# Will this change to a Trainium2 kernel pass its check?

The kernel runs 3 model parts in a row (tinyllama, hgrn, minicpm2) on the 8 cores of one Trainium2 chip. It is written with Tile and Bass and kept as a source tree under src/, which a build step joins into one file. The check builds it, runs it in the instruction-level simulator with the race detector on, and compares the outputs with a reference. The source before the change passes.

## The change

~~~diff
--- a/src/minicpm2/plan.py
+++ b/src/minicpm2/plan.py
@@ -28,9 +28,9 @@
 LOADS = [
     Load("k_past", "upA", "proj2B", _past("minicpm2_k_past")),
     Load("wq3", "gatesB", "qkv3", by_ktiles(KT, 320, 4, lambda ins: [(at, ins["minicpm2_w_" + x]) for at, x in ((0, "q"), (192, "k"), (256, "v"))])),
-    Load("v_past", "up2", "mix", _past("minicpm2_v_past")),
+    Load("v_past", "tail", "mix", _past("minicpm2_v_past")),
     Load("wp3", "tail", "proj3", rows_192("minicpm2_w_o_own")),
-    Load("wgu3", "tail", "up3", by_ktiles(KT, 960, 1, lambda ins: [(0, ins["minicpm2_w_gate"]), (480, ins["minicpm2_w_up"])])),
+    Load("wgu3", "qkv3", "up3", by_ktiles(KT, 960, 1, lambda ins: [(0, ins["minicpm2_w_gate"]), (480, ins["minicpm2_w_up"])])),
     Load("wd3", "qkv3", "up3", [([120, 4, 1536], _down)]),
 ]
 EXCHANGES = {
--- a/src/schedule.py
+++ b/src/schedule.py
@@ -16,7 +16,7 @@
     ("part1A", "y0gA", "y0g sums A"),
     ("zA", "part1B", "xg2A", "xg2 sums A", "y0gB", "y0g sums B"),
     ("zB", "xg2B", "xg2 sums B", "part2A", "part2T", "x3"),
-    ("y0A", "m", "part2D", "x4", "y0B", "y1A", "y1B", "y2"),
+    ("y0A", "y0B", "part2D", "m", "x4", "y1A", "y1B", "y2"),
 )
 ORDERED = {getattr(mybir.EngineType, e) for e in ("PE", "Activation", "DVE", "Pool", "SP")}
 ANY = tuple(range(7))
@@ -99,37 +99,30 @@
     down, projected = mlp2.down(cx, A, ANY), project2.run(cx, B, 6)
     some(up, 1)
     go(up)
-    cx.stream.hold(some(down, 1))
-    cx.stream.feed("v_past")
-    some(down, 5)
+    some(down, 6)
     some(projected, 1)
     cx.spare = (2, 3)
     some(turning, 4)
     go(projected, down, turning)
     tail, scale = mlp2.up(cx, TAIL, B, ANY, early=True), mlp2.row(cx, B)
     cx.stream.hold(some(tail, 1))
-    cx.stream.feed("wp3", "wgu3")
+    cx.stream.feed("v_past", "wp3")
     go(scale, tail, mlp2.down(cx, TAIL, ANY))
 def minicpm2(cx):
-    body = (unit for stage in (mlp2.up(cx, BODY, B, (0, 1, 2)), mlp2.down(cx, BODY, (0, 1, 2))) for unit in stage)
+    body = (unit for stage in (mlp2.up(cx, BODY, B, (4, 5, 6)), mlp2.down(cx, BODY, (4, 5, 6))) for unit in stage)
     go(finish2.reduce(cx, A, A, 6))
     some(body, 1)
     go(finish2.reduce(cx, TAIL, B, 6))
     some(body, 1)
     asking = qkv3.run(cx)
     cx.stream.hold(some(asking, 1))
-    cx.stream.feed("wd3")
-    some(body, 1)
-    go(asking, finish1.store(cx, A, 6))
+    cx.stream.feed("wgu3", "wd3")
+    some(body, 2)
+    go(asking, finish1.store(cx, A, 6), finish1.store(cx, B, 5))
     scored = scores.run(cx)
     some(scored, 1)
-    some(body, 1)
-    go(scored)
-    go(mix.run(cx))
-    go(body, project3.run(cx))
-    go(finish2.reduce(cx, BODY, B, 2))
-    matmul.keep_warm(cx, 5120, 3)
-    up = mlp3.up(cx)
-    some(up, 1)
-    go(finish1.store(cx, B, 6), finish2.store(cx, A, 2), finish2.store(cx, B, 0), up, mlp3.down(cx), finish3.run(cx))
+    go(body, scored, mix.run(cx))
+    go(finish2.reduce(cx, BODY, B, 2), project3.run(cx), finish2.store(cx, A, 2), finish2.store(cx, B, 0))
+    matmul.keep_warm(cx, 7168, 3)
+    go(mlp3.up(cx), mlp3.down(cx), finish3.run(cx))
 
~~~

## Review

The diff reorders the names in one group in src/schedule.py and changes the second argument of v_past and wgu3 in LOADS. This look starts from the hunk at line 16 of src/schedule.py: what do the names in each group stand for, what does ORDERED do, and how do go and some interleave the units?

~~~text
$ cat -n src/schedule.py | sed -n '1,80p'
1	from concourse import bass, mybir
2	from src.common import arena, consts, matmul, vectors
3	from src.common.chunks import A, B, BODY, TAIL
4	from src.common.ctx import BF16, F32, Ctx
5	from src.common.exchange import Exchange
6	from src.common.stream import Stream
7	from src.common.weave import run as go, some
8	from src.tinyllama import plan as p1, inputs, qkv as qkv1, attention, project as project1, mlp as mlp1, finish as finish1
9	from src.hgrn import plan as p2, gates, scan, project as project2, mlp as mlp2, finish as finish2
10	from src.minicpm2 import plan as p3, cache, qkv as qkv3, scores, mix, project as project3, mlp as mlp3, finish as finish3
11	LOADS = p1.LOADS + p2.LOADS + p3.LOADS
12	BUFFERS = consts.BUFFERS + p1.BUFFERS + p2.BUFFERS + p3.BUFFERS + [b for load in LOADS for b in load.buffers()]
13	EXCHANGES = p1.EXCHANGES | p2.EXCHANGES | p3.EXCHANGES
14	GROUPS = (
15	    ("mixA", "mixB", "xg1A", "xg1B", "xg1 sums A", "xg1 sums B"),
16	    ("part1A", "y0gA", "y0g sums A"),
17	    ("zA", "part1B", "xg2A", "xg2 sums A", "y0gB", "y0g sums B"),
18	    ("zB", "xg2B", "xg2 sums B", "part2A", "part2T", "x3"),
19	    ("y0A", "m", "part2D", "x4", "y0B", "y1A", "y1B", "y2"),
20	)
21	ORDERED = {getattr(mybir.EngineType, e) for e in ("PE", "Activation", "DVE", "Pool", "SP")}
22	ANY = tuple(range(7))
23	def run(tc, ins, outs):
24	    places = arena.solve(BUFFERS)
25	    with tc.tile_pool(name="arena", bufs=1) as sbuf, tc.psum_pool(name="banks", bufs=1) as psum:
26	        cx = Ctx(tc, dict(ins), outs, sbuf, psum, places)
27	        owned = bass.ds((cx.pid % 6) * 256, 256)
28	        for name in ("hgrn_w_o", "minicpm2_w_o"):
29	            cx.ins[name + "_own"] = cx.ins[name][:, owned]
30	        cx.stream = Stream(cx, LOADS)
31	        with tc.manual_schedule(engines=ORDERED):
32	            start(cx)
33	            hgrn(cx, tinyllama(cx))
34	            minicpm2(cx)
35	            cx.exchange.finish()
36	def start(cx):
37	    consts.warm(cx)
38	    consts.identity(cx, "ident", BF16)
39	    consts.identity(cx, "ident32", F32)
40	    inputs.load(cx)
41	    inputs.load_small(cx)
42	    vectors.load(cx)
43	    cx.stream.feed("wo1", "wgu1")
44	    cx.exchange = Exchange(cx, [[(name, EXCHANGES[name]) for name in group] for group in GROUPS])
45	def tinyllama(cx):
46	    qkv1.run(cx)
47	    consts.build(cx)
48	    attention.run(cx, {1: lambda: attention.send(cx, A), 2: lambda: attention.send(cx, B)})
49	    vectors.turn(cx)
50	    gates.prepare(cx)
51	    first, second = project1.run(cx, A, 0), project1.run(cx, B, 1)
52	    some(first, 1)
53	    some(second, 1)
54	    go(first, second)
55	    up, scale = mlp1.up_by_rows(cx, A), mlp1.row(cx, A)
56	    cx.stream.hold(some(up, 1))
57	    cx.stream.feed("wd1", "wg2", "wp2", "wgu2", "k_past")
58	    some(up, 6)
59	    some(scale, 1)
60	    some(up, 3)
61	    go(scale)
62	    some(up, 4)
63	    scale, down = mlp1.row(cx, B), mlp1.down(cx, A, ANY)
64	    some(scale, 1)
65	    go(up)
66	    up = mlp1.up(cx, B, early=True)
67	    some(up, 1)
68	    go(scale)
69	    some(up, 1)
70	    go(down)
71	    return up
72	def hgrn(cx, up):
73	    summed = finish1.reduce(cx, A, 6)
74	    some(up, 2)
75	    some(summed, 1)
76	    some(up, 1)
77	    go(summed)
78	    go(up)
79	    cx.stream.feed("wgu2_rest")
80	    p2.join_ends(cx)
~~~

GROUPS at lines 14 to 20 lists exchanges, not SBUF slots, and line 44 passes them to Exchange; ORDERED at line 21 names five engines, and line 31 passes it to manual_schedule; how go and some interleave was not shown. From line 44: what does the order of names within a group in the Exchange class decide?

~~~text
$ cat -n src/common/exchange.py | sed -n '1,80p'
1	from concourse import mybir
2	from concourse.replica_groups import get_cc_xor_peer_info
3	from src.common.ctx import F32
4	GROUPS = [list(range(8))]
5	ARMS = 256
6	FROM_ALL = "recv3"
7	DRAM = "dram"
8	SLOTS = 64
9	ROWS = "R p f -> S p R f"
10	class Exchange:
11	    def __init__(self, cx, groups):
12	        self.cx, self.groups, self.at, self.todo, self.unread = cx, groups, -1, [], {}
13	        self._open_next()
14	    def _open_next(self):
15	        self.at += 1
16	        if self.at == len(self.groups):
17	            return
18	        cx, group = self.cx, self.groups[self.at]
19	        self.todo = [name for name, _ in group]
20	        self._settle()
21	        landing = [self._landing(*tile) for _, tiles in group for tile in tiles]
22	        slots = SLOTS if self.at == 0 else 2 * len(landing)
23	        self.opening = cx.tc.collective(replica_groups=GROUPS, shared_outs=landing, sems=slots, stream=f"group{self.at % 2}")
24	        self.cc = self.opening.__enter__()
25	        self.free = list(self.cc.sems)
26	    def _landing(self, buffer, chunk, shape, dtype):
27	        cx = self.cx
28	        if buffer != DRAM:
29	            tile = cx.tile(buffer, shape, dtype, chunk)
30	            if buffer == FROM_ALL:
31	                cx.nc.gpsimd.memset(tile[:], 0.0)
32	            return tile[:]
33	        cx.live[DRAM + chunk] = cx.nc.dram_tensor(f"landing_{chunk}", list(shape), dtype)
34	        return cx[DRAM + chunk][:, :, :]
35	    def _sent(self, name):
36	        assert self.todo.pop(0) == name, name
37	        if not self.todo:
38	            self.opening.__exit__(None, None, None)
39	            self._open_next()
40	    def _settle(self, loose=2):
41	        for key in list(self.unread)[: max(len(self.unread) - loose, 0)]:
42	            cc, slot, count, sources = self.unread.pop(key)
43	            cc.wait_inc(slot, count, acquire_for_writing=sources, block_collective=True)
44	    def finish(self):
45	        self._settle(0)
46	    def send(self, name, parts, form="repeat"):
47	        assert self.todo[0] == name, (self.todo, name)
48	        self._settle(3)
49	        cc, arrived, read = self.cc, self.free.pop(), self.free.pop()
50	        total = 0
51	        for dst, src, pattern in parts:
52	            total += cc.remote_dma_broadcast_einops(dst, src, remote_sem=arrived, local_sem=read, **{form: pattern})
53	        cc.wait_inc(arrived, total, acquire=[dst for dst, _, _ in parts])
54	        count = len(parts) * self.cx.nc.gpsimd.remote_dma_broadcast_local_sem_inc
55	        self.unread[name] = (cc, read, count, [src for _, src, _ in parts])
56	        self._sent(name)
57	    def send_192(self, name, full, half, sent_full, sent_half):
58	        self.send(name, [(full, sent_full, ROWS), (half[0:64, 1:9], sent_half, ROWS), (half[64:128, 0:8], sent_half, ROWS)])
59	    def send_words(self, name, dst, src):
60	        self.send(name, [(dst[:].bitcast(F32), src[:].bitcast(F32), ROWS)])
61	    def send_to_rank0(self, name, dst, slot, src):
62	        assert self.todo[0] == name, (self.todo, name)
63	        cx, cc, arrived = self.cx, self.cc, self.free.pop()
64	        for arm in cx.tc.SwitchCoreId([mybir.EngineType.Pool], n=ARMS):
65	            rank = arm.logical % 8
66	            peer = _route(arm, rank, 0)
67	            cc.remote_dma(slot(rank), src, remote_sem=arrived, pid=peer.peer_pid, routing_id=peer.peer_routing_id, dma_engine_mask=peer.peer_dma_mask)
68	            if rank == 0:
69	                engines = sum(bin(_route(arm, r, 0).peer_dma_mask).count("1") for r in range(8))
70	                cc.wait_inc(arrived, engines, acquire=[dst])
71	        self._sent(name)
72	def _route(arm, sender, receiver):
73	    return get_cc_xor_peer_info(arm.logical - arm.logical % 8 + sender, sender ^ receiver, node_id_4=arm.node_id_4)
~~~

GROUPS at lines 14 to 20 names exchanges and line 30 builds Stream from LOADS, while lines 56, 57 and 79 call hold and feed. From line 30: which queue or engine issues a fed load, what does hold do to it, and does the order of LOADS matter?

~~~text
$ cat -n src/common/stream.py | sed -n '1,80p'
1	from concourse import mybir
2	from src.common.ctx import BF16
3	RING = 4
4	class Load:
5	    def __init__(self, name, first, last, pieces):
6	        self.name, self.first, self.last, self.pieces = name, first, last, pieces
7	    def buffers(self):
8	        out = []
9	        for i, (shape, *_) in enumerate(self.pieces):
10	            size = 2
11	            for n in shape[1:]:
12	                size *= n
13	            out.append((f"{self.name}.{i}", size, self.first, self.last))
14	        return out
15	class Stream:
16	    def __init__(self, cx, loads):
17	        self.cx, self.turn, self.gate = cx, 0, None
18	        self.loads = {load.name: load for load in loads}
19	        self.arrived = {load.name: [] for load in loads}
20	        self.ring = [cx.tc.alloc_semaphore(f"weights{i}") for i in range(RING)]
21	    def feed(self, *names, count=None):
22	        for name in names:
23	            todo = self.loads[name].pieces[len(self.arrived[name]) :]
24	            for shape, fill, *prepare in todo[:count]:
25	                self._start(name, shape, fill, *prepare)
26	    def hold(self, instruction):
27	        self.gate = instruction
28	    def _start(self, name, shape, fill, prepare=None):
29	        cx, semaphore = self.cx, self.ring[self.turn % RING]
30	        self.turn += 1
31	        tile = cx.tile(f"{name}.{len(self.arrived[name])}", shape, BF16)
32	        parts = fill(cx.ins, tile)
33	        if prepare is not None:
34	            prepare(cx.nc, tile)
35	        with cx.tc.tile_critical(name="load", done={(semaphore, 16 * len(parts)): [tile]}):
36	            section = cx.tc.active_crit_inst
37	            for dst, src in parts:
38	                cx.nc.sync.dma_start(out=dst, in_=src).then_inc(semaphore, 16)
39	        if self.gate is not None:
40	            how = mybir.DependencyInfo(mybir.DependencyClass.Sync, mybir.DependencyReason.DATA)
41	            cx.tc.add_manual_dep(section, self.gate.ins.name, how, reason="weights held for an exchange")
42	            self.gate = None
43	        self.arrived[name].append(tile)
44	    def ktile(self, name, k, *more):
45	        for tile in [tile for load in (name, *more) for tile in self.arrived[load]]:
46	            if k < tile.shape[1]:
47	                return tile[:, k, :]
48	            k -= tile.shape[1]
49	        raise IndexError((name, k))
50	def by_ktiles(count, columns, chunk, parts):
51	    def piece(k, n):
52	        def fill(ins, t):
53	            out = []
54	            for at, src in parts(ins):
55	                src = src.rearrange("(kt p) n -> p kt n", p=128)[:, k : k + n]
56	                out.append((t[:, :, at : at + src.shape[2]], src))
57	            return out
58	        return [128, n, columns], fill
59	    return [piece(k, min(chunk, count - k)) for k in range(0, count, chunk)]
~~~

Lines 24 and 12 of src/schedule.py place the buffers of each Load through arena.solve, and the diff changes the first stage name of v_past and wgu3. From the plan hunk: what are the three BUFFERS, LOADS and EXCHANGES of src/minicpm2/plan.py, with sizes and stages?

~~~text
$ cat -n src/minicpm2/plan.py | sed -n '1,75p'
1	from src.common.ctx import BF16
2	from src.common.stream import Load, by_ktiles
3	from src.hgrn.plan import rows_192
4	from src.minicpm2.config import BLOCKS, KT, PAIRS, SEQS
5	BUFFERS = [
6	    ("kT3", PAIRS * 642 * 2, "mid", "scores"),
7	    ("h3", KT * 24 * 2, "qkv3", "qkv3"), ("flat3", 1280, "qkv3", "qkv3"), ("angles3", 128, "up2", "qkv3"),
8	    ("rot3", 1024, "qkv3", "qkv3", 3), ("turned3", 512, "qkv3", "qkv3"), ("new_v", 128, "up2", "mix"),
9	    ("qz", 1880, "up2", "scores"), ("own3", 48, "up2", "mix"), ("spread3", 48, "mix", "mix"),
10	    ("p3", 1284, "scores", "mix"), ("pT3", 720, "mix", "mix"), ("p_new", 144, "up2", "mix"),
11	    ("m4", 768, "mix", "mix"), ("mA", 48, "mix", "fin3"), ("mB", 48, "mix", "fin3"),
12	    ("m_full", 384, "tail", "proj3"), ("m_half", 448, "tail", "proj3"),
13	    ("xn3", 192, "proj3", "proj3"), ("sq3", 96, "proj3", "proj3"), ("x4", 100, "proj3", "fin3"), ("x4_all", 832, "tail", "fin3"),
14	    ("h4", KT * 24 * 2, "up3", "up3"), ("side3", 960, "up3", "up3"), ("hid3", 960, "up3", "up3"), ("hidT3", 192, "up3", "up3"),
15	    ("part3", 768, "up3", "fin3"), ("y2", 768, "fin3", "fin3"), ("recv3", 6144, "tail", "fin3"),
16	]
17	STEP = 3
18	def _past(name):
19	    def piece(b):
20	        def fill(ins, t):
21	            return [(t[:], ins[name].rearrange("b h (p k) e -> p (b h) (k e)", k=BLOCKS)[:, b : b + STEP])]
22	        return [128, STEP, BLOCKS * 64], fill
23	    return [piece(b) for b in range(0, SEQS, STEP)]
24	def past(cx, name, b, k):
25	    return cx.stream.arrived[name][b // STEP][:, b % STEP, k * 64 : k * 64 + 64]
26	def _down(ins, t):
27	    return [(t[:], ins["minicpm2_w_down"].rearrange("(k p) n -> p k n", p=120))]
28	LOADS = [
29	    Load("k_past", "upA", "proj2B", _past("minicpm2_k_past")),
30	    Load("wq3", "gatesB", "qkv3", by_ktiles(KT, 320, 4, lambda ins: [(at, ins["minicpm2_w_" + x]) for at, x in ((0, "q"), (192, "k"), (256, "v"))])),
31	    Load("v_past", "up2", "mix", _past("minicpm2_v_past")),
32	    Load("wp3", "tail", "proj3", rows_192("minicpm2_w_o_own")),
33	    Load("wgu3", "tail", "up3", by_ktiles(KT, 960, 1, lambda ins: [(0, ins["minicpm2_w_gate"]), (480, ins["minicpm2_w_up"])])),
34	    Load("wd3", "qkv3", "up3", [([120, 4, 1536], _down)]),
35	]
36	EXCHANGES = {
37	    "m": [("m_full", "", [128, 8, SEQS], BF16), ("m_half", "", [128, 9, SEQS], BF16)],
38	    "x4": [("x4_all", "", [128, 8, 50], BF16)],
39	    "y2": [("recv3", "", [128, 8, 384], BF16)],
40	}
~~~

The exchange lines assert that sends follow the group order; Stream issues each load on nc.sync, and a hold adds its dependency to the next piece started; plan.py places v_past from up2 to mix. Open hazards: send order, arena bytes, PSUM banks of body, SP queue blocking, semaphore slots. Which banks does the hgrn MLP named in the minicpm2 hunk hold across units, and when does body send part2D?

~~~text
$ cat -n src/hgrn/mlp.py | sed -n '1,80p'
1	from src.common import glu, matmul, norm
2	from src.common.chunks import within
3	from src.common.ctx import BF16, F32
4	from src.hgrn.config import D, KT, OWNERS
5	def row(cx, whole):
6	    return norm.gathered_row(cx, cx["sums_allxg2" + whole.name][:OWNERS], whole.groups, D, "row4", (7,), whole.name)
7	def up(cx, part, whole, ring, early=False):
8	    x = cx["xg2_all" + whole.name]
9	    tokens = within(part, whole)
10	    hid = cx.tile("hid2", [128, 4, part.n], BF16, part.name)
11	    ktiles = [(k, x[:, k // 2, (k % 2) * whole.n + tokens.start : (k % 2) * whole.n + tokens.stop]) for k in range(KT)]
12	    for i in range(4):
13	        ps = cx.bank([128, 2, part.n], F32, ring)
14	        for side, at in enumerate((i * 128, 512 + i * 128)):
15	            last = matmul.accumulate(cx, [(ps[:, side], lambda k, at=at: cx.stream.ktile("wgu2", k, "wgu2_rest")[:, at : at + 128])], ktiles)
16	        if early and i == 0:
17	            yield last
18	        glu.gated_pair(cx, ps[:], cx["row4" + whole.name][:, tokens], hid[:, i, :])
19	        yield
20	def down(cx, part, ring):
21	    nc, hid, n = cx.nc, cx["hid2" + part.name], part.n
22	    out = cx.tile("part2", [128, 8, 2, n], BF16)
23	    nc.gpsimd.memset(out[:, OWNERS:], 0.0)
24	    for s in range(OWNERS):
25	        ps = cx.bank([128, 2, n], F32, ring)
26	        for m in range(2):
27	            at = s * 256 + m * 128
28	            matmul.accumulate(cx, [(ps[:, m], lambda k, at=at: cx.stream.ktile("wd2", k)[:, at : at + 128])], [(k, hid[:, k, :]) for k in range(4)])
29	        (nc.scalar.copy if s % 2 else nc.vector.tensor_copy)(out[:, s], ps[:])
30	        yield
31	    recv = cx["recv2" + part.name]
32	    cx.exchange.send("part2" + part.name, [(recv[:], out[:].rearrange("p s m t -> p s (m t)"), "R p S f -> S p R f")], form="rearrange")
~~~

The hgrn MLP lines show up and down taking cx.bank per loop step at lines 13 and 25, four yields then six, and part2D sent at line 32 only after the last. The old code finished body after mix. From the go and some of the minicpm2 hunk, imported from src.common.weave: in what rotation does go(body, scored, mix.run(cx)) advance its units?

~~~text
$ cat -n src/common/weave.py | sed -n '1,40p'
1	def run(*stages):
2	    for stage in stages:
3	        for _ in stage:
4	            pass
5	def some(stage, units):
6	    out = None
7	    for _ in range(units):
8	        out = next(stage, None)
9	    return out
~~~

src/common/weave.py runs the stages one after another, so body ends, and sends part2D, before scored and mix start their remainders; which stage sends m was not shown. From cx.tile and cx.bank at lines 10, 13 and 22 of src/hgrn/mlp.py: how does src/common/ctx.py place a tile and a bank, and what happens to the earlier holder?

~~~text
$ cat -n src/common/ctx.py | sed -n '1,60p'
1	from concourse import mybir
2	BF16, F32, I32 = mybir.dt.bfloat16, mybir.dt.float32, mybir.dt.int32
3	ALU, ACT = mybir.AluOpType, mybir.ActivationFunctionType
4	BANK = 2048
5	class Ctx:
6	    def __init__(self, tc, ins, outs, sbuf, psum, places):
7	        self.tc, self.nc, self.ins, self.outs = tc, tc.nc, ins, outs
8	        self.sbuf, self.psum, self.places = sbuf, psum, places
9	        self.live, self.turns = {}, {}
10	        self.pid = self.nc.sync.partition_id()
11	    def tile(self, name, shape, dtype, chunk=""):
12	        place = name + chunk if name + chunk in self.places else name
13	        offset, step, slots = self.places[place]
14	        turn = self.turns.get(place, 0)
15	        self.turns[place] = turn + 1
16	        size = 2 if dtype == BF16 else 4
17	        for n in shape[1:]:
18	            size *= n
19	        assert size <= step, f"{name}: {size} bytes in a buffer of {step}"
20	        t = self.sbuf.tile(list(shape), dtype, offset=offset + (turn % slots) * step, name=f"{name}{turn}")
21	        self.live[name + chunk] = t
22	        return t
23	    def __getitem__(self, name):
24	        return self.live[name]
25	    def bank(self, shape, dtype, ring):
26	        turn = self.turns.get(ring, 0)
27	        self.turns[ring] = turn + 1
28	        return self.psum.tile(list(shape), dtype, offset=ring[turn % len(ring)] * BANK, name=f"bank{ring[turn % len(ring)]}")
~~~

src/common/ctx.py lines 25 to 28 pick a bank by a counter per ring, with no check against another ring's holder. Open hazard: the body ring, now (4, 5, 6), takes banks between the first unit of asking and its rest. From asking = qkv3.run(cx) in the diff: which banks does src/minicpm2/qkv.py hold across its yields?

~~~text
$ cat -n src/minicpm2/qkv.py | sed -n '1,70p'
1	from src.common import norm, transpose, vectors
2	from src.common.ctx import ALU, BF16, F32
3	from src.minicpm2.config import D, GROUP, KT, OWNERS, ROWS, SEQS
4	def prepare(cx):
5	    nc = cx.nc
6	    a = cx.tile("angles3", [SEQS, 2, 32], BF16)
7	    for i, name in enumerate(("minicpm2_cos", "minicpm2_sin")):
8	        nc.scalar.dma_start(out=a[:, i, :], in_=cx.ins[name][0].partition_broadcast(SEQS))
9	    nc.gpsimd.memset(cx.tile("qz", [128, 940], BF16)[:], 0.0)
10	    for name, n in (("new_v", 64), ("p_new", ROWS)):
11	        nc.gpsimd.memset(cx.tile(name, [128, n], BF16)[:], 0.0)
12	    own = cx.tile("own3", [ROWS, SEQS], BF16)
13	    nc.gpsimd.memset(own[:], 1.0)
14	    for base, step in ((0, 1), (GROUP - 1, -1)):
15	        nc.gpsimd.affine_select(out=own[:], in_=own[:], compare_op=ALU.is_ge, fill=0.0, base=base, pattern=[[-GROUP * step, SEQS]], channel_multiplier=step)
16	def gained(cx, gathered, gain, name):
17	    h = cx.tile(name, [128, OWNERS, 2, SEQS], BF16)
18	    at = vectors.ROWS[gain]
19	    g = cx["vec"][:, at : at + KT].rearrange("p (c m) -> p c m", m=2).unsqueeze(3).to_broadcast([128, OWNERS, 2, SEQS])
20	    x = gathered[:, :OWNERS, 0:48].rearrange("p c (m t) -> p c m t", m=2)
21	    cx.nc.vector.tensor_tensor(out=h[:], in0=x, in1=g, op=ALU.mult)
22	    sums = norm.total(cx, gathered[0:SEQS, :OWNERS, 48:50].bitcast(F32))
23	    return h, norm.scale_columns(cx, sums[:], D)
24	def run(cx):
25	    nc = cx.nc
26	    h, scale = gained(cx, cx["x3_all"], "minicpm2_g_a", "h3")
27	    ps = cx.bank([SEQS, 320], F32, (0,))
28	    for k in range(KT):
29	        last = nc.tensor.matmul(ps[:], lhsT=h[:, k // 2, k % 2, :], rhs=cx.stream.ktile("wq3", k), start=k == 0, stop=k == KT - 1)
30	    yield last
31	    flat = cx.tile("flat3", [SEQS, 5, 2, 32], F32)
32	    nc.vector.tensor_scalar(out=flat[:], in0=ps[:].rearrange("t (h s e) -> t h s e", s=2, e=32), scalar1=scale[:], scalar2=None, op0=ALU.mult)
33	    nc.gpsimd.tensor_copy(cx["new_v"][:SEQS], flat[:, 4].rearrange("t s e -> t (s e)"))
34	    turned = _rotate(cx, flat)
35	    yield
36	    _place(cx, turned)
37	def _rotate(cx, flat):
38	    nc, a = cx.nc, cx["angles3"]
39	    cos, sin = (a[:, i, :].unsqueeze(1).to_broadcast([SEQS, 8, 32]) for i in range(2))
40	    out = cx.tile("turned3", [SEQS, 4, 2, 32], BF16)
41	    heads = flat[:, 0:4].rearrange("t h s e -> t (h s) e")
42	    straight, crossed = cx.tile("rot3", [SEQS, 4, 2, 32], F32), cx.tile("rot3", [SEQS, 4, 2, 32], F32)
43	    nc.vector.tensor_tensor(out=straight[:].rearrange("t h s e -> t (h s) e"), in0=heads, in1=cos, op=ALU.mult)
44	    nc.vector.tensor_tensor(out=crossed[:].rearrange("t h s e -> t (h s) e"), in0=heads, in1=sin, op=ALU.mult)
45	    nc.vector.tensor_tensor(out=out[:, :, 0], in0=straight[:, :, 0], in1=crossed[:, :, 1], op=ALU.subtract)
46	    nc.vector.tensor_tensor(out=out[:, :, 1], in0=straight[:, :, 1], in1=crossed[:, :, 0], op=ALU.add)
47	    return out
48	def _place(cx, turned):
49	    nc, kT, qz = cx.nc, cx["kT3"], cx["qz"]
50	    ps = cx.bank([64, 4, SEQS], BF16, (1,))
51	    for n in range(4):
52	        transpose.to_bank(cx, ps[:, n, :], [(0, turned[:, n].rearrange("t s e -> t (s e)"))])
53	    for two in range(2):
54	        rows = slice(two * 64, two * 64 + 64)
55	        to = qz[rows, two * 3 : two * 3 + 936].rearrange("p (j r) -> p j r", r=78)[:, :, 0:3]
56	        src = ps[:, 0:3, two::2].rearrange("p g j -> p j g")
57	        nc.vector.tensor_scalar(out=to, in0=src, scalar1=0.125, scalar2=None, op0=ALU.mult)
58	        nc.vector.tensor_copy(kT[rows, :, 640], ps[:, 3, two::2])
~~~

src/minicpm2/qkv.py line 27 takes bank 0 and line 30 yields before line 32 reads it; body on (4, 5, 6) does not take bank 0, so that hazard closes. From some(scored, 1) before the rest of body in the diff: which banks, yields and sends do scores, mix, project, mlp and finish in src/minicpm2 contain, and is bank 4, 5 or 6 among them?

~~~text
$ grep -rnE 'cx\.bank\(|yield|\.send|def run|keep_warm|p3"|ring|total\(' src/minicpm2
src/minicpm2/mix.py:5:def run(cx):
src/minicpm2/mix.py:6:    nc, p, new_v = cx.nc, cx["p3"], cx["new_v"]
src/minicpm2/mix.py:7:    ps = cx.bank([128, BLOCKS, ROWS], BF16, (4,))
src/minicpm2/mix.py:12:    new = cx.bank([SEQS, ROWS], BF16, (5,))
src/minicpm2/mix.py:17:    yield
src/minicpm2/mix.py:18:    out = cx.bank([128, 6, 64], F32, (6,))
src/minicpm2/mix.py:26:    yield
src/minicpm2/mix.py:32:    ps = cx.bank([64, 6, 128], BF16, (0,))
src/minicpm2/mix.py:39:    cx.exchange.send_192("m", cx["m_full"], cx["m_half"], mA[:], mB[:])
src/minicpm2/mlp.py:8:    gate, lift = (cx.bank([SEQS, HIDDEN], F32, (n,)) for n in (4, 5))
src/minicpm2/mlp.py:12:        yield
src/minicpm2/mlp.py:16:    ps = cx.bank([120, 4, SEQS], BF16, (6,))
src/minicpm2/mlp.py:20:    yield
src/minicpm2/mlp.py:23:    ps = cx.bank([128, 384], F32, (0,))
src/minicpm2/mlp.py:29:    yield
src/minicpm2/project.py:6:def run(cx):
src/minicpm2/project.py:8:    banks = [cx.bank([128, SEQS], F32, (1 + m,)) for m in range(2)]
src/minicpm2/project.py:9:    targets = [(banks[m][:], lambda k, m=m: cx.stream.ktile("wp3", k)[:, m * 128 : m * 128 + 128]) for m in range(2)]
src/minicpm2/project.py:12:    yield
src/minicpm2/project.py:21:    cx.exchange.send_words("x4", cx["x4_all"], x4)
src/minicpm2/project.py:22:    yield
src/minicpm2/plan.py:10:    ("p3", 1284, "scores", "mix"), ("pT3", 720, "mix", "mix"), ("p_new", 144, "up2", "mix"),
src/minicpm2/plan.py:14:    ("h4", KT * 24 * 2, "up3", "up3"), ("side3", 960, "up3", "up3"), ("hid3", 960, "up3", "up3"), ("hidT3", 192, "up3", "up3"),
src/minicpm2/plan.py:15:    ("part3", 768, "up3", "fin3"), ("y2", 768, "fin3", "fin3"), ("recv3", 6144, "tail", "fin3"),
src/minicpm2/plan.py:32:    Load("wp3", "tail", "proj3", rows_192("minicpm2_w_o_own")),
src/minicpm2/plan.py:33:    Load("wgu3", "tail", "up3", by_ktiles(KT, 960, 1, lambda ins: [(0, ins["minicpm2_w_gate"]), (480, ins["minicpm2_w_up"])])),
src/minicpm2/plan.py:34:    Load("wd3", "qkv3", "up3", [([120, 4, 1536], _down)]),
src/minicpm2/finish.py:3:def run(cx):
src/minicpm2/finish.py:6:    cx.exchange.send_to_rank0("y2", recv[:], lambda r: recv[:, r], cx["part3"][:])
src/minicpm2/finish.py:7:    ps = cx.bank([128, 384], F32, (1,))
src/minicpm2/finish.py:21:    yield
src/minicpm2/cache.py:5:def turn(cx, ring):
src/minicpm2/cache.py:9:        ps = cx.bank([128, BLOCKS * 128], BF16, ring())
src/minicpm2/cache.py:14:        yield
src/minicpm2/scores.py:4:def run(cx):
src/minicpm2/scores.py:6:    ps = cx.bank([ROWS, 1024], F32, (2,))
src/minicpm2/scores.py:10:    yield
src/minicpm2/scores.py:11:    p = cx.tile("p3", [ROWS, 642], BF16)
src/minicpm2/scores.py:13:    yield
src/minicpm2/qkv.py:22:    sums = norm.total(cx, gathered[0:SEQS, :OWNERS, 48:50].bitcast(F32))
(45 lines in all)
~~~

The grep shows scores taking bank 2 with 1024 F32 columns, so banks 2 and 3, and mix taking 4, 5, 6 and 0 after body; body on (4, 5, 6) meets none held. Open: bytes released at stage names now that v_past and wgu3 start later. From p2.LOADS and p2.BUFFERS in src/schedule.py: until which stages do hid2, part2, wgu2 and wd2 live?

~~~text
$ cat -n src/hgrn/plan.py | sed -n '1,80p'
1	from src.common.chunks import A, B, BODY, TAIL
2	from src.common.ctx import BF16, F32
3	from src.common.stream import Load, by_ktiles
4	from src.hgrn.config import KT
5	BUFFERS = [
6	    ("half_bias", 8, "in", "gatesB"), ("bias_o", 512, "in", "proj2B"), ("ones_row", 384, "in", "proj2B"),
7	    ("row3", 768, "gatesA", "gatesB", 2), ("gate_pre", 768, "gatesA", "gatesB", 2), ("gate_tanh", 768, "gatesA", "gatesB", 2),
8	    ("keep", 768, "gatesA", "gatesB", 4), ("leave", 768, "gatesA", "gatesB", 2), ("feed", 768, "gatesA", "gatesB", 4),
9	    ("lift2", 768, "gatesA", "gatesB", 2), ("side2", 384, "gatesA", "gatesB", 4), ("trail", 768, "gatesA", "gatesB", 4),
10	    ("z", 384, "gatesA", "mix", 4), ("z_full", 3072, "upB", "proj2B"), ("z_half", 3456, "upB", "proj2B"),
11	    ("xn2", 1536, "downB", "proj3", 2), ("xg2", 768, "downB", "mix", 2), ("xg2_allA", 6144, "upB", "proj3"), ("xg2_allB", 6144, "gatesB", "proj3"),
12	    ("row4", 768, "mid", "proj3", 2), ("hid2", 1536, "mid", "proj3", 3),
13	    ("part2", 6144, "up2", "up3", 2), ("recv2A", 6144, "gatesB", "proj3"), ("recv2T", 768, "gatesB", "proj3"), ("recv2D", 5376, "tail", "proj3"),
14	    ("y1", 1536, "up2", "fin3"), ("x3", 100, "tail", "up3"), ("x3_all", 832, "gatesB", "qkv3"),
15	]
16	def rows_192(name):
17	    def fill(ins, t):
18	        src = ins[name]
19	        whole = src.rearrange("(c r) n -> r c n", r=192)
20	        pairs = src.rearrange("(j h r) n -> h r j n", h=2, r=192)
21	        return [(t[:, 0:8], whole[0:128]), (t[0:64, 8:12], pairs[0, 128:192]), (t[64:128, 8:12], pairs[1, 128:192])]
22	    return [([128, KT, 256], fill)]
23	_gate_up = by_ktiles(KT, 1024, 1, lambda ins: [(0, ins["hgrn_w_mgate"]), (512, ins["hgrn_w_mup"])])
24	LOADS = [
25	    Load("wg2", "upA", "gatesB", by_ktiles(KT, 640, 2, lambda ins: [(0, ins["hgrn_w_f"]), (256, ins["hgrn_w_u"]), (448, ins["hgrn_w_y"])])),
26	    Load("wp2", "upA", "proj2B", rows_192("hgrn_w_o_own")),
27	    Load("wgu2", "upA", "proj3", _gate_up[:3]),
28	    Load("wgu2_rest", "gatesA", "proj3", _gate_up[3:]),
29	    Load("wd2", "gatesB", "proj3", by_ktiles(4, 1536, 1, lambda ins: [(0, ins["hgrn_w_mdown"])])),
30	]
31	def join_ends(cx):
32	    for t in cx.stream.arrived["wg2"]:
33	        cx.nc.scalar.copy(t[:, :, 192:256], t[:, :, 384:448])
34	def _half(c):
35	    every = [128, 8, 2 * c.n]
36	    return {
37	        "z": [("z_full", c.name, [128, 8, c.n], BF16), ("z_half", c.name, [128, 9, c.n], BF16)],
38	        "xg2": [("xg2_all", c.name, every, BF16)],
39	        "xg2 sums ": [("sums_all", "xg2" + c.name, [8, c.n], F32)],
40	        "y1": [("dram", "y1" + c.name, [8, c.n // c.groups, c.groups * 256], BF16)],
41	    }
42	EXCHANGES = {name + c.name: tiles for c in (A, B) for name, tiles in _half(c).items()}
43	EXCHANGES |= {"part2" + c.name: [("recv2", c.name, [128, 8, 2 * c.n], BF16)] for c in (A, TAIL, BODY)}
44	EXCHANGES["x3"] = [("x3_all", "", [128, 8, 50], BF16)]
~~~

hid2, wgu2 and wd2 end at proj3, as do xg2_allB and row4, and part2 ends at up3 with 2 slots; so body before mix stays inside its stages. Open: the store of B moved from after x4 to the query stage. From finish1.store in the diff: which bank, tiles and send does src/tinyllama/finish.py use, and on which engine does it wait?

~~~text
$ cat -n src/tinyllama/finish.py | sed -n '1,60p'
1	from src.common import residual
2	from src.common.ctx import ACT, BF16
3	def reduce(cx, chunk, bank):
4	    nc, n = cx.nc, chunk.n
5	    y = cx.tile("y0", [128, 2, n], BF16, chunk.name)
6	    residual.reduce_received(cx, cx["recv1" + chunk.name], cx["xn1" + chunk.name][:], y[:], (bank,))
7	    residual.gather_with_gain(cx, chunk, y[:], "hgrn_g_a", "y0g")
8	    sq = cx.tile("sq", [128, 2, n], BF16, "y0g" + chunk.name)
9	    nc.scalar.activation(out=sq[:], in_=y[:], func=ACT.Square)
10	    yield
11	    residual.send_sums(cx, chunk, "y0g")
12	    yield
13	def store(cx, chunk, bank):
14	    residual.store(cx, "y0", cx["y0" + chunk.name], chunk, cx.outs[0], 8, (bank,))
15	    yield
~~~

src/tinyllama/finish.py lines 13 to 15 hand the tile y0 and a one-bank ring to residual.store; the send and its engine were not shown there. Open: that store's temporary tiles, the stage order, and keep_warm widened to 7168. From those names: which tiles, banks and sends do residual.store and keep_warm use in src/common, and where does "tail" stand in the stage list?

~~~text
$ grep -rnE 'warm|cx\.tile\(|cx\.bank\(|def store|rank0\(|outs?\[|"tail"|512\)|range\(.*columns' src/common
src/common/norm.py:6:    mean = cx.tile("tiny", shape, F32)
src/common/norm.py:11:    guess, y0 = cx.tile("tiny", shape, I32), cx.tile("tiny", shape, I32)
src/common/norm.py:16:        square, rest, better = (cx.tile("tiny", shape, F32) for _ in range(3))
src/common/norm.py:24:    ps = cx.bank([128, n * rows], F32, ring)
src/common/norm.py:28:    out = cx.tile(name, [128, n * rows], F32, chunk)
src/common/norm.py:29:    nc.scalar.copy(out[:], ps[:])
src/common/norm.py:34:    ps = cx.bank([rows, groups], F32, ring)
src/common/norm.py:44:    ps = cx.bank([rows, groups], F32, ring)
src/common/norm.py:50:    out = cx.tile("tiny", [parts.shape[0], parts.shape[2]], F32)
src/common/norm.py:51:    cx.nc.vector.tensor_reduce(out=out[:], in_=parts.rearrange("p r n -> p n r"), axis=mybir.AxisListType.X, op=ALU.add)
src/common/stream.py:31:        tile = cx.tile(f"{name}.{len(self.arrived[name])}", shape, BF16)
src/common/consts.py:9:    ("warm", 1024, FIRST, LAST),
src/common/consts.py:20:    ("sq", 768, "proj", "tail", 2),
src/common/consts.py:26:    t = cx.tile(name, [128, 128], dtype)
src/common/consts.py:29:def warm(cx):
src/common/consts.py:30:    cx.nc.vector.memset(cx.tile("warm", [128, 512], BF16)[:], 0.0)
src/common/consts.py:33:    nc.vector.memset(cx.tile("ones32", [128, 128], F32)[:], 1.0)
src/common/consts.py:34:    nc.vector.memset(cx.tile("ones", [128, 1], BF16)[:], 1.0)
src/common/consts.py:35:    t = cx.tile("turn", [128, 128], BF16)
src/common/consts.py:40:    nc.vector.memset(cx.tile("ones_row", [1, 192], BF16)[:], 1.0)
src/common/consts.py:41:    t = cx.tile("mask", [128, 128], BF16)
src/common/vectors.py:10:    t = cx.tile("vec_rows", [COUNT, 128], BF16)
src/common/vectors.py:20:    b = cx.tile("bias_o", [1, 256], BF16)
src/common/vectors.py:24:    ps = cx.bank([128, COUNT], BF16, (7,))
src/common/vectors.py:26:    nc.vector.tensor_copy(cx.tile("vec", [128, COUNT], F32)[:], ps[:])
src/common/matmul.py:9:def keep_warm(cx, columns, bank):
src/common/matmul.py:10:    ps = cx.bank([128, 512], F32, (bank,))
src/common/matmul.py:11:    for at in range(0, columns, 512):
src/common/matmul.py:13:        cx.nc.tensor.matmul(ps[:, :n], lhsT=cx["ident"][:], rhs=cx["warm"][:, :n], start=True, stop=True)
src/common/exchange.py:29:            tile = cx.tile(buffer, shape, dtype, chunk)
src/common/exchange.py:61:    def send_to_rank0(self, name, dst, slot, src):
src/common/glu.py:4:    pre = cx.tile("pre", [128, n], F32)
src/common/glu.py:9:    pre, side = cx.tile("pre", [128, 2, n], F32), cx.tile("side", [128, n], BF16)
src/common/glu.py:15:    pre, lift, side = cx.tile("pre", [64, n], F32), cx.tile("lift", [64, n], BF16), cx.tile("side", [64, n], BF16)
src/common/timeline.py:11:    "tail",
src/common/softmax.py:5:    low = cx.tile("tiny", [n, 1], F32)
src/common/softmax.py:7:    total = cx.tile("tiny", [n, 1], F32)
src/common/softmax.py:12:    inverse = cx.tile("tiny", [total.shape[0], 1], F32)
src/common/residual.py:7:    ps = cx.bank([128, n], F32, ring)
src/common/residual.py:13:    sent = cx.tile(name, [128, 2, n], BF16)
(48 lines in all)
~~~

The last result showed keep_warm writing one bank of 512 columns from the constant tiles ident and warm, and residual.py taking one bank at line 7; it did not show the body of residual.store, its send, or the neighbours of "tail" at src/common/timeline.py:11. Those and arena.solve stay open. Does the check on the changed kernel pass?

## Verdict

1. The change sends y0B and part2D before m, runs the rest of body before the rest of scored and before mix, moves body to banks (4, 5, 6), and starts v_past and wgu3 later.
2. Send order: weave.py runs stages in turn, so both stores come first, then part2D (hgrn/mlp.py:32), m (mix.py:39) and x4 (project.py:21). This agrees with the new group; that the stores send y0 and y1 is likely, not read.
3. Banks: qkv.py:27 holds bank 0 until line 32, and scores.py:6 holds banks 2 and 3 across its yield. Body takes 4, 5, 6. Mix takes 4, 5, 6 after body ended. No held bank is retaken.
4. Tiles: hid2, wgu2, wd2 and xg2_allB last until proj3, so wgu3 from qkv3 cannot be placed on them. hid2 has three slots. part2 has two; BODY likely reuses the slot of A, whose read is settled when the group opens after x3, because exchange.py:40 leaves two sends unsettled.
5. Loads: v_past, wp3, wgu3, wd3 keep their relative order, so the ring turns stay the same; the hold now gates v_past first.
6. keep_warm repeats writes to bank 3 after scores ended.
7. Open: arena.solve with the shorter lifetimes, and the body of residual.store. The placement weighs most; shorter lifetimes likely still fit, and the order of the stores among themselves is unchanged. The kernel likely passes.

Forecast: passes.

## The check

~~~text
tile_stack_tinyllama_hgrn_minicpm2.py: 41 modules, 1381 lines
Relative error of output 0 in the simulator: 4.647e-03
Relative error of output 1 in the simulator: 6.338e-03
Relative error of output 2 in the simulator: 6.594e-03
1 passed
~~~

## What the pass rests on

The run passed, so placement and stores held, though their lines were not read. The choice that weighs most is the body ring (4, 5, 6), against bank 0 held by src/minicpm2/qkv.py:27 across its yield while two body units run. From the old ring in the diff: who else in src/ counts on the ring (0, 1, 2), which decides where those units land?

~~~text
$ grep -rnE '\(0, 1, 2|\(4, 5, 6|range\(3\)\)' src
src/schedule.py:81:    go(gates.run(cx, A, (0, 1, 2, 3, 4)), scan.run(cx, A))
src/schedule.py:94:    gated = gates.run(cx, B, (0, 1, 2, 3, 4))
src/schedule.py:112:    body = (unit for stage in (mlp2.up(cx, BODY, B, (4, 5, 6)), mlp2.down(cx, BODY, (4, 5, 6))) for unit in stage)
src/common/norm.py:16:        square, rest, better = (cx.tile("tiny", shape, F32) for _ in range(3))
src/tinyllama/qkv.py:5:BANKS = (4, 5, 6)
~~~

src/schedule.py:112 is the one literal ring of three body banks; a ring (0, 1, 2) would start at zero, so the fourth up unit would take bank 0, which qkv.py:32 has not yet read. From cx.bank and its psum.tile with an offset: when does the library release an earlier tile whose bytes a new tile takes?

~~~text
$ grep -rnE 'overlap|offset=|def release|auto_release|waiting for tile slot|release_tile|last_use|implicit' lib/concourse/tile.py
(library or docs, not printed)
~~~

The library hits in lib/concourse/tile.py, at lines 78, 596, 2147 and 2149, did not show when an earlier tile is released; the question stays open. From psum.tile with offset in src/common/ctx.py:28: where in lib/concourse do the pool's tile and the release of a slot stand, and which text describes a tile placed at an offset?

~~~text
$ grep -rnE '[Rr]elease.*(tile|slot)|tile slot|offset: *(int|Optional|None)|at an offset|same bytes' lib/concourse
(library or docs, not printed)
~~~

That search pointed to line 128 of lib/concourse/tile_rust.pyi, an optional offset argument, and showed releases per tile in tile_autobufs.py, but not when one comes due; that stays open. From the offset argument that src/common/ctx.py:28 passes: what does the stub text around line 128 say of a tile whose offset another tile still holds?

~~~text
$ cat -n lib/concourse/tile_rust.pyi | sed -n '100,178p'
(library or docs, not printed)
~~~

The stub lines show an offset argument of tile and no rule for an earlier holder, so the moment of release stays open. src/schedule.py:112 with the ring (0, 1, 2) for up would put its fourth unit on bank 0, which qkv.py:27 still holds. Does the bank choice alone decide whether the check passes?

The ring (4, 5, 6) keeps body clear of bank 0, which qkv.py:27 takes, line 29 fills before the yield and line 32 reads after it. Two up units now stand between. With the ring (0, 1, 2) for up, its four units take banks 0, 1, 2 and 0. The fourth bank tile likely has to wait for the DVE read of line 32, which is written after the fourth unit's own work; likely the scheduler finds a cycle and refuses the kernel.

~~~diff
--- a/src/schedule.py
+++ b/src/schedule.py
@@ -109,7 +109,7 @@
     cx.stream.feed("v_past", "wp3")
     go(scale, tail, mlp2.down(cx, TAIL, ANY))
 def minicpm2(cx):
-    body = (unit for stage in (mlp2.up(cx, BODY, B, (4, 5, 6)), mlp2.down(cx, BODY, (4, 5, 6))) for unit in stage)
+    body = (unit for stage in (mlp2.up(cx, BODY, B, (0, 1, 2)), mlp2.down(cx, BODY, (4, 5, 6))) for unit in stage)
     go(finish2.reduce(cx, A, A, 6))
     some(body, 1)
     go(finish2.reduce(cx, TAIL, B, 6))
~~~

Deadlock at the build: Tile's scheduler likely reports a wait for the tile slot of bank0, because the fourth body unit needs the bank that the query projection has not yet read out.

~~~text
tile_stack_tinyllama_hgrn_minicpm2.py: 41 modules, 1381 lines
E   concourse.bass_interp.DeadlockException: Deadlock detected!
E   Tile bank0_3182 (needed by I-3183, InstMatmult from src/common/matmul.py:7) is waiting for a slot of tag 'offset=0 bytes=2048 bufs=1 align_bytes=32' of pool 'banks' (bufs=1); all of that tag's slots are held by bank0_3062.
E   If the tiles on a line above must be live at the same time, raise bufs= for their tag or give some of them another tag.
E   If tiles on the same bytes must be live at the same time, give one of them other bytes, for example with offset= or a larger ring window.
Core 0 deadlocked waiting for tile slot bank0_3182 (space=PSUM, bytes=262144, tag=Some("offset=0 bytes=2048 bufs=1 align_bytes=32_banks_98")) in I-3183
(cores stuck: [0]; every core's waits and its program are in check.log)
1 failed
~~~

## Why

In the changed src/schedule.py the third and fourth body units, the last two of up, are written between the first unit of asking and its rest. src/minicpm2/qkv.py takes bank 0 at line 27, fills it at line 29 and reads it at line 32, after the yield at line 30. On the ring (4, 5, 6) neither unit takes bank 0, and the check passed. With the ring of up alone set to (0, 1, 2), the fourth unit takes bank 0 before that read is written, and Tile's scheduler stopped at the build: bank0_3182 waited for the slot held by bank0_3062, likely the query's bank. The runs do not isolate the send order or the later loads.

In these versions, body units written between the query's fill and its read held on banks other than 0, and the build failed when one of them took bank 0.

Read before the verdict: src/schedule.py:1-80, src/common/exchange.py:1-80, src/common/stream.py:1-80, src/minicpm2/plan.py:1-75, src/hgrn/mlp.py:1-80, src/common/weave.py:1-40, src/common/ctx.py:1-60, src/minicpm2/qkv.py:1-70, src/hgrn/plan.py:1-80, src/tinyllama/finish.py:1-60.
